# Will this change to a Trainium2 kernel pass its check?

The kernel runs 3 model parts in a row (qformer, siglip, santa) on the 8 cores of one Trainium2 chip. It is written with Tile and Bass and kept as a source tree under src/, which a build step joins into one file. The check builds it, runs it in the instruction-level simulator with the race detector on, and compares the outputs with a reference. The source before the change passes.

## The change

~~~diff
--- a/src/qformer/layer.py
+++ b/src/qformer/layer.py
@@ -14,7 +14,6 @@
             s.wait(engine, biased)
         warm(s, 2, 7)
         turned = selfattn.turn(s, plan)
-        normed = scalars.first_close(s, plan, 7)
         scores, v_0, v_1 = selfattn.project(s, plan, turned)
         evacs = [source.turn(s, plan, 0, 2, "act")]
         exps, v_1 = selfattn.soften(s, plan, scores, v_1)
@@ -27,7 +26,6 @@
         out = [evac() for evac in evacs]
         for mark, bank in zip(out, (2, 3, 7)):
             s.banks([mark], bank)
-        s.banks([normed], 7)
         s.banks(turned, 4, 0, 5)
         s.keep(mixed, plan.mix1)
         s.banks([mixed[0]], 6)
@@ -37,67 +35,73 @@
         s.keep([marks[2]], plan.v, plan.p, plan.pT)
         s.rest(plan.mem, plan.memT, plan.cols_self, *plan.soft.tensors, consts.eye, consts.ones)
     wires.post("mix1", [gather(plan.all1[:, :, :], plan.mix1[:, :], ROWS)])
-def source_rows(kit, plan, stream):
-    with section(kit, "source_rows") as s:
+KEYS = range(0, 4), range(4, 11)
+THIRD = range(0, 8), range(8, 11)
+def source_keys(kit, plan, stream):
+    with section(kit, "source_keys") as s:
         out = [source.turn(s, plan, 2, 4, "act")()]
         started = close.residual(s, FIRST, plan.b_o, plan.x)
         out += [source.turn(s, plan, 3, 0, "dve")(), source.turn_rest(s, plan, 2, 5, "dve")()]
+        columns = scalars.first_close(s, plan, 7)
+        s.wait("pe", *out)
+        part = source.keys(s, plan, 2, KEYS[0])
         touched = touch(s, 3, plan.w_o[:, 5, 0:384])
         source.pair_weights(s, plan, 0, plan.w_ck)
-        gate = s.gate(touched)
-        for mark, bank in zip(out, (4, 0, 5)):
+        gate = s.gate(part)
+        for mark, bank in zip((*out, columns, part, touched), (4, 0, 5, 7, 2, 3)):
             s.banks([mark], bank)
         s.banks([started], *FIRST)
-        s.banks([touched], 3)
         s.keep([started], plan.x, plan.b_o, kit.consts.eye, kit.consts.ones)
         s.rest(plan.mem, plan.memT, plan.w_ck, plan.w_2, plan.w_o, kit.consts.zeros)
     stream.batch("w_cq", gate)
 def first_close(kit, plan, wires, stream):
     with section(kit, "first_close") as s:
         picked = close.pick(s, plan, plan.all1)
+        paired = source.pair_weights(s, plan, 1, plan.w_cv)
         projected = close.project(s, plan, FIRST, plan.mixT, plan.w_o, picked)
         gate, keys = s.gate(projected[1]), []
-        fill = lambda: keys.append(source.keys(s, plan, 2))
-        normed = close.norm(s, plan, FIRST, (0, 3), projected, plan.x1T, plan.cols_a, fill)
+        ahead = lambda: keys.append(source.keep_keys(s, plan, 2, source.keys(s, plan, 2, KEYS[1])))
+        fill = lambda: source.third_head(s, plan, 4, THIRD[0], [paired])
+        normed = close.norm(s, plan, FIRST, (0, 3), projected, plan.x1T, plan.cols_a, fill, ahead)
+        out = source.keep_third(s, plan, 4, source.third_head(s, plan, 4, THIRD[1]))
         s.keep(keys, plan.ck_a)
         s.banks(keys, 2)
+        s.keep(out[:1], plan.ck_b)
+        s.keep(out[1:], plan.v_2)
+        s.banks(out, 4)
         s.keep([normed[2], normed[5]], plan.x1T)
         s.banks([normed[2]], 0)
         s.banks([normed[5]], 3)
         s.banks([normed[2], normed[5]], *FIRST)
         s.keep(picked, plan.all1)
-        s.rest(plan.mixT, plan.xn, plan.w_o, plan.w_ck, plan.memT)
+        s.rest(plan.mixT, plan.xn, plan.w_o, plan.w_ck, plan.w_cv, plan.w_2, plan.memT)
         s.rest(plan.cols_a, *plan.stats.tensors, kit.consts.eye, kit.consts.power)
-        s.banks([warm(s, 2, 5)], 5)
+        s.banks([warm(s, 1, 5)], 5)
     stream.batch("vec2", gate)
     wires.swap("keys a", source.swap(plan, "keys a"))
+    wires.swap("keys b", source.swap(plan, "keys b"))
 SCORES = (4, 5, 6, 7, 0, 1)
 CROSS_MIX = (5, 6)
 def cross_start(kit, plan, wires):
     with section(kit, "cross_start") as s:
-        paired = source.pair_weights(s, plan, 1, plan.w_cv)
         asked = cross.queries(s, plan, 2, ())
+        third = source.turn_back(s, plan, 3)
         scored = cross.scores(s, plan, SCORES, (0, 1), [asked[1]])
-        third_k, third_v = source.third_head(s, plan, 3, paired)
         evacs = [source.values(s, plan, 0, 0, "act"), source.values(s, plan, 2, 1, "dve")]
         tops = [cross.peaks(s, plan, h, SCORES, scored[2 * h : 2 * h + 2]) for h in range(2)]
         exps = cross.exponentials(s, plan, 0, SCORES, tops[:1])
-        keys, values = third_k(), third_v()
-        third = source.turn_back(s, plan, 2, [values])
         out = [evac() for evac in evacs]
-        s.keep([keys], plan.ck_b)
         s.keep([*out, third], plan.cv)
         s.banks(out[:1], 0)
         s.banks(out[1:], 1)
-        s.banks([asked[1], third], 2)
-        s.banks([keys, values], 3)
+        s.banks([asked[1]], 2)
+        s.banks([third], 3)
         s.banks(exps[1:], 4, 5)
         s.banks(tops[1:], 6, 7)
         s.keep([asked[1]], plan.cq_a, plan.cq_b)
         s.keep(exps, plan.cp, plan.soft.sm)
         s.keep([exps[1], tops[1]], plan.soft.nb)
-        s.rest(plan.x1T, plan.w_cq, plan.cols_a, plan.ck_a, plan.v_2, plan.w_2, plan.w_cv, plan.memT, kit.consts.eye)
-    wires.swap("keys b", source.swap(plan, "keys b"))
+        s.rest(plan.x1T, plan.w_cq, plan.cols_a, plan.ck_a, plan.v_2, plan.w_cv, plan.memT, kit.consts.eye)
     wires.swap("values", source.swap(plan, "values"))
 def cross_attention(kit, plan, wires, stream, pack):
     with section(kit, "cross_attention") as s:
--- a/src/qformer/source.py
+++ b/src/qformer/source.py
@@ -11,20 +11,23 @@
     moves = [(spots[:, k, i * 128 : (i + 1) * 128], plan.mem[:, m + i, 8 + k :: K]) for i in range(2) for k in range(3)]
     flipped = flips(s, moves, after)
     return lambda: copy(s, engine, plan.memT[:, 8:11, m * 128 : (m + 2) * 128], spots, [flipped])
-def keys(s, plan, bank):
-    out = s.kit.f32(bank)
-    done = chain(s, out, [(plan.w_ck[:, t, 0:128], plan.memT[:, t, :]) for t in range(K)])
-    return add_col(s, "act", plan.ck_a[:, 0, :], out, plan.cols_a[:, 12:13], [done])
+def keys(s, plan, bank, tiles):
+    pairs = [(plan.w_ck[:, t, 0:128], plan.memT[:, t, :]) for t in tiles]
+    return chain(s, s.kit.f32(bank), pairs, start=0 in tiles, stop=K - 1 in tiles)
+def keep_keys(s, plan, bank, done):
+    return add_col(s, "act", plan.ck_a[:, 0, :], s.kit.f32(bank), plan.cols_a[:, 12:13], [done])
 def pair_weights(s, plan, half, weights):
     return s.op("pool", (), s.kit.pool.tensor_copy, plan.w_2[:, :, 64 * half : 64 * half + 64], weights[:, :, 128:192])
-def third_head(s, plan, bank, paired):
+def third_head(s, plan, bank, tiles, after=()):
+    pairs = [(plan.w_2[:, t, :], plan.memT[:, t, :]) for t in tiles]
+    return chain(s, s.kit.f32(bank), pairs, after, start=0 in tiles, stop=K - 1 in tiles)
+def keep_third(s, plan, bank, done):
     out = s.kit.f32(bank)
-    done = chain(s, out, [(plan.w_2[:, t, :], plan.memT[:, t, :]) for t in range(K)], [paired])
-    k_out = lambda: add_col(s, "dve", plan.ck_b[:, 0, :], out[LOW, :], plan.cols_a[LOW, 13:14], [done])
-    return k_out, lambda: copy(s, "act", plan.v_2[HIGH, :], out[HIGH, :], [done])
-def turn_back(s, plan, bank, after):
+    k_out = add_col(s, "act", plan.ck_b[:, 0, :], out[LOW, :], plan.cols_a[LOW, 13:14], [done])
+    return k_out, copy(s, "dve", plan.v_2[HIGH, :], out[HIGH, :], [done])
+def turn_back(s, plan, bank):
     spots = s.kit.bf16(bank)[:, 0:256].rearrange("p (m n) -> p m n", m=4)
-    flipped = flips(s, [(spots[:, m, :], plan.v_2[HIGH, m * 128 : (m + 1) * 128]) for m in range(4)], after, base=64)
+    flipped = flips(s, [(spots[:, m, :], plan.v_2[HIGH, m * 128 : (m + 1) * 128]) for m in range(4)], base=64)
     return copy(s, "act", plan.cv[:, 0:4, 128:192], spots, [flipped])
 def values(s, plan, m, bank, engine):
     out = s.kit.f32(bank)
--- a/src/schedule.py
+++ b/src/schedule.py
@@ -35,7 +35,7 @@
         start(kit, one, two, three)
         stream.batch("w_o", flight=4)
         qformer.self_attention(kit, one, wires)
-        qformer.source_rows(kit, one, stream)
+        qformer.source_keys(kit, one, stream)
         qformer.first_close(kit, one, wires, stream)
         qformer.cross_start(kit, one, wires)
         qformer.cross_attention(kit, one, wires, stream, two.pack)
@@ -51,8 +51,8 @@
         siglip.hand_over(kit, two, wires, stream, three)
         wires.close()
         wires = Exchange(kit, three.posts(two))
+        santa.columns(kit, three, wires, two.all_xn3T)
         siglip.rows_out(kit, two, wires)
-        santa.columns(kit, three, wires, two.all_xn3T)
         santa.attend(kit, three, wires)
         siglip.output(kit, two)
         santa.finish(kit, three, wires, two.x2_cols)
~~~

## Review

The diff moves key chains, the third-head chain and first_close columns between sections of src/qformer/layer.py and changes a call to close.norm. This read of layer.py, the file of the first hunks, asks which sections, banks and marks surround the moved operations before the change.

~~~text
$ cat -n src/qformer/layer.py | sed -n '1,78p'
1	from src.common.exchange import gather, scatter
2	from src.common.matmul import pace, preload, touch, warm
3	from src.common.order import section
4	from src.qformer import close, cross, fold, mlp, scalars, selfattn, source
5	from src.siglip import config as after
6	ROWS = "R p n -> S p R n"
7	FIRST = (6, 1)
8	def self_attention(kit, plan, wires):
9	    consts = kit.consts
10	    with section(kit, "self_attention") as s:
11	        warm(s, 7, 7)
12	        biased = scalars.self_attention(s, plan, 6)
13	        for engine in ("act", "dve"):
14	            s.wait(engine, biased)
15	        warm(s, 2, 7)
16	        turned = selfattn.turn(s, plan)
17	        normed = scalars.first_close(s, plan, 7)
18	        scores, v_0, v_1 = selfattn.project(s, plan, turned)
19	        evacs = [source.turn(s, plan, 0, 2, "act")]
20	        exps, v_1 = selfattn.soften(s, plan, scores, v_1)
21	        def fill(h):
22	            if h == 0:
23	                evacs.append(source.turn_rest(s, plan, 0, 3, "dve"))
24	            if h == 2:
25	                evacs.append(source.turn(s, plan, 1, 7, "dve"))
26	        marks, turned, mixed = selfattn.mix(s, plan, exps, (v_0, v_1), fill)
27	        out = [evac() for evac in evacs]
28	        for mark, bank in zip(out, (2, 3, 7)):
29	            s.banks([mark], bank)
30	        s.banks([normed], 7)
31	        s.banks(turned, 4, 0, 5)
32	        s.keep(mixed, plan.mix1)
33	        s.banks([mixed[0]], 6)
34	        s.banks([mixed[1]], 1)
35	        s.keep([marks[2]], plan.xs, plan.x, plan.xqT, plan.xsT, plan.w_q, plan.w_k, plan.w_v)
36	        s.keep([marks[2]], plan.q_a, plan.q_b, plan.k_a, plan.k_b)
37	        s.keep([marks[2]], plan.v, plan.p, plan.pT)
38	        s.rest(plan.mem, plan.memT, plan.cols_self, *plan.soft.tensors, consts.eye, consts.ones)
39	    wires.post("mix1", [gather(plan.all1[:, :, :], plan.mix1[:, :], ROWS)])
40	def source_rows(kit, plan, stream):
41	    with section(kit, "source_rows") as s:
42	        out = [source.turn(s, plan, 2, 4, "act")()]
43	        started = close.residual(s, FIRST, plan.b_o, plan.x)
44	        out += [source.turn(s, plan, 3, 0, "dve")(), source.turn_rest(s, plan, 2, 5, "dve")()]
45	        touched = touch(s, 3, plan.w_o[:, 5, 0:384])
46	        source.pair_weights(s, plan, 0, plan.w_ck)
47	        gate = s.gate(touched)
48	        for mark, bank in zip(out, (4, 0, 5)):
49	            s.banks([mark], bank)
50	        s.banks([started], *FIRST)
51	        s.banks([touched], 3)
52	        s.keep([started], plan.x, plan.b_o, kit.consts.eye, kit.consts.ones)
53	        s.rest(plan.mem, plan.memT, plan.w_ck, plan.w_2, plan.w_o, kit.consts.zeros)
54	    stream.batch("w_cq", gate)
55	def first_close(kit, plan, wires, stream):
56	    with section(kit, "first_close") as s:
57	        picked = close.pick(s, plan, plan.all1)
58	        projected = close.project(s, plan, FIRST, plan.mixT, plan.w_o, picked)
59	        gate, keys = s.gate(projected[1]), []
60	        fill = lambda: keys.append(source.keys(s, plan, 2))
61	        normed = close.norm(s, plan, FIRST, (0, 3), projected, plan.x1T, plan.cols_a, fill)
62	        s.keep(keys, plan.ck_a)
63	        s.banks(keys, 2)
64	        s.keep([normed[2], normed[5]], plan.x1T)
65	        s.banks([normed[2]], 0)
66	        s.banks([normed[5]], 3)
67	        s.banks([normed[2], normed[5]], *FIRST)
68	        s.keep(picked, plan.all1)
69	        s.rest(plan.mixT, plan.xn, plan.w_o, plan.w_ck, plan.memT)
70	        s.rest(plan.cols_a, *plan.stats.tensors, kit.consts.eye, kit.consts.power)
71	        s.banks([warm(s, 2, 5)], 5)
72	    stream.batch("vec2", gate)
73	    wires.swap("keys a", source.swap(plan, "keys a"))
74	SCORES = (4, 5, 6, 7, 0, 1)
75	CROSS_MIX = (5, 6)
76	def cross_start(kit, plan, wires):
77	    with section(kit, "cross_start") as s:
78	        paired = source.pair_weights(s, plan, 1, plan.w_cv)
~~~

Layer.py showed that sections close with banks, keep and rest, and that source_rows lists neither cols_a nor w_cv. The name section is imported from src.common.order at line 3; this read asks how keep, banks, rest, gate, wait and op record ordering across and inside sections.

~~~text
$ cat -n src/common/order.py | sed -n '1,80p'
1	from contextlib import contextmanager
2	ENGINES = ("pe", "act", "dve", "pool")
3	RING = 8
4	VECTORS = 3
5	class Lines:
6	    def __init__(self, tc):
7	        names = [*ENGINES, *(f"load{k}" for k in range(RING)), *(f"vec{k}" for k in range(VECTORS))]
8	        self.semaphores = {name: tc.alloc_semaphore(name) for name in names}
9	        self.gate, self.opened = tc.alloc_semaphore("gate"), 0
10	def whole(tensor):
11	    return tensor[tuple(slice(None) for _ in tensor.shape)]
12	class Section:
13	    def __init__(self, kit, lines, done):
14	        self.kit, self.lines, self.done = kit, lines, done
15	        self.count, self.reached, self.first, self.fixed = {}, {}, None, {}
16	        self.engines = {"pe": kit.pe, "act": kit.act, "dve": kit.dve, "pool": kit.pool, "sp": kit.sp}
17	    def mark(self, line, ins, by=1):
18	        ins.then_inc(self.lines[line], by)
19	        self.count[line] = self.count.get(line, 0) + by
20	        self.first = self.first or (line, self.count[line])
21	        return line, self.count[line]
22	    def wait(self, engine, *marks):
23	        for mark in marks:
24	            line, n = mark
25	            if self.reached.get((engine, line), 0) < n:
26	                self.engines[engine].wait_ge(self.lines[line], n)
27	                self.reached[engine, line] = n
28	    def op(self, engine, after, call, *args, **kwargs):
29	        self.wait(engine, *after)
30	        return self.mark(engine, call(*args, **kwargs))
31	    def gate(self, *marks):
32	        self.wait("pool", *marks)
33	        lines = self.kit.lines
34	        self.kit.pool.nop().then_inc(lines.gate, 1)
35	        lines.opened += 1
36	        return lines.opened
37	    def keep(self, marks, *tensors):
38	        for t in tensors:
39	            if id(t) in self.kit.fixed:
40	                self.fixed[id(t)] = t
41	        for line, n in marks:
42	            more = [whole(t) for t in tensors if id(t) not in self.fixed]
43	            self.done.setdefault((self.lines[line], n), []).extend(more)
44	    def rest(self, *tensors):
45	        self.keep([*self.count.items()], *tensors)
46	    def banks(self, marks, *numbers):
47	        self.keep(marks, *(self.kit.arena.banks[k] for k in numbers))
48	@contextmanager
49	def section(kit, name):
50	    done = {}
51	    with kit.tc.tile_critical(name=name, done=done):
52	        s = Section(kit, kit.lines.semaphores, done)
53	        yield s
54	        s.rest()
55	        if s.fixed:
56	            line, n = s.first
57	            done.setdefault((s.lines[line], n), []).extend(whole(t) for t in s.fixed.values())
~~~

The layer.py lines did not show the bodies of the close calls; line 61 passes fill to close.norm, and the diff adds an ahead argument that close.py is not shown to gain. This read asks which parameters norm takes, when it runs them, and which banks it writes.

~~~text
$ cat -n src/qformer/close.py | sed -n '1,70p'
1	from concourse.bass import ds
2	from src.common import rows
3	from src.common.matmul import affine_col, chain, copy, flips
4	from src.common.norm import normalize, shift, statistics
5	from src.qformer import config as c
6	K = c.TILES
7	CHUNKS = rows.cuts(2)
8	def residual(s, banks, bias, x):
9	    rows.start(s, banks, s.kit.consts.ones, bias)
10	    return rows.add(s, banks, s.kit.consts.eye, x)
11	def residual_turned(s, banks, bias, turned):
12	    rows.start(s, banks, s.kit.consts.ones, bias)
13	    for i, bank in enumerate(banks):
14	        mark = turn_back(s, rows.region(s.kit, bank), turned, s.kit.consts.eye, i)
15	    return mark
16	def turn_back(s, out, turned, eye, i):
17	    for t in range(K):
18	        mark = chain(s, out[:, t::K], [(turned[:, t, :], eye[:, 64 * i : 64 * i + 64])], start=False, stop=False)
19	    return mark
20	def pick(s, plan, received):
21	    here = ds(s.kit.half["dve"], 1)
22	    pairs = received[:, :, 0:128].rearrange("p (g t) n -> p t g n", t=2)[:, here, :, :].squeeze(1)
23	    marks = [copy(s, "dve", plan.mixT[:, 0:4, :], pairs)]
24	    thirds = received[:, :, 128:192].rearrange("p (j h t) n -> p t h j n", t=2, h=2)
25	    for h in range(2):
26	        for q in range(2):
27	            at = slice(q * 64, (q + 1) * 64)
28	            marks.append(copy(s, "dve", plan.mixT[h * 64 : (h + 1) * 64, 4:6, at], thirds[at, here, h, :, :].squeeze(1)))
29	    return marks
30	def project(s, plan, banks, mix, w, picked):
31	    outs = [rows.region(s.kit, bank) for bank in banks]
32	    for out, at in zip(outs, CHUNKS):
33	        chain(s, out, [(mix[:, t, :], w[:, t, at]) for t in range(4)], picked[:1], start=False, stop=False)
34	    return [chain(s, out, [(mix[:, t, :], w[:, t, at]) for t in (4, 5)], picked[1:], start=False) for out, at in zip(outs, CHUNKS)]
35	def norm(s, plan, banks, turn_banks, projected, out, columns, fill, ahead=None):
36	    kit, stats = s.kit, plan.stats.view(2, 128)
37	    chunks = [rows.region(kit, bank) for bank in banks]
38	    root, _ = statistics(s, stats, chunks, c.EPS, [[m] for m in projected])
39	    shifted = shift(s, stats, root)
40	    if ahead:
41	        ahead()
42	    ready = [
43	        normalize(s, "dve", stats, plan.xn[:, CHUNKS[0]], chunks[0], [root]),
44	        normalize(s, "act", stats, plan.xn[:, CHUNKS[1]], chunks[1], [shifted]),
45	    ]
46	    fill()
47	    marks = []
48	    for i, engine in enumerate(("dve", "act")):
49	        bank = kit.bf16(turn_banks[i])
50	        spots = [bank[:, t * 128 : (t + 1) * 128] for t in range(3)]
51	        flipped = flips(s, [(spots[t], plan.xn[:, 3 * i + t :: K]) for t in range(3)], ready)
52	        for t in range(3):
53	            k = slice(3 * i + t, 3 * i + t + 1)
54	            gain, bias = columns[:, k], columns[:, slice(K + k.start, K + k.stop)]
55	            marks.append(affine_col(s, engine, out[:, 3 * i + t, :], spots[t], gain, bias, [flipped]))
56	    return marks
~~~

Order.py showed per-section counts starting at zero and keep mapping marks to tensors; close.py lines 35 to 46 showed ahead run between shift and normalize, fill after. The diff moves wires.swap of keys b and reorders schedule.py around Exchange; this read, from the import at layer.py line 1, asks how the exchange orders posts and swaps.

~~~text
$ cat -n src/common/exchange.py | sed -n '1,75p'
1	from concourse import mybir
2	from concourse.libnrt import PhysicalAddress, get_dma_mask_from_physical, logical_to_physical_core_id
3	from src.common.mesh import CORES
4	GROUP = [list(range(CORES))]
5	NODE = 128
6	class Exchange:
7	    def __init__(self, kit, posts):
8	        self.kit, self.posts = kit, posts
9	        shared = [ap for aps in posts.values() for ap in aps]
10	        self.context = kit.tc.collective(replica_groups=GROUP, shared_outs=shared, sems=len(posts))
11	        self.cc = self.context.__enter__()
12	        self.slots = dict(zip(posts, self.cc.sems, strict=True))
13	    def post(self, name, sends):
14	        total = 0
15	        for kind, dst, src, pattern, sizes in sends:
16	            form = {kind: pattern, "sizes": sizes}
17	            total += self.cc.remote_dma_broadcast_einops(dst, src, remote_sem=self.slots[name], **form)
18	        self.cc.wait_inc(self.slots[name], total, acquire=list(self.posts[name]))
19	    def swap(self, name, sends):
20	        for arm in self.kit.tc.SwitchCoreId([mybir.EngineType.Pool], n=NODE):
21	            route = self.route(arm.logical, arm.logical ^ 1)
22	            for dst, src in sends:
23	                self.cc.remote_dma(dst, src, remote_sem=self.slots[name], **route)
24	            total = len(sends) * engines(route)
25	        self.cc.wait_inc(self.slots[name], total, acquire=list(self.posts[name]))
26	    def to_first(self, name, sends):
27	        slot = self.slots[name]
28	        for arm in self.kit.tc.SwitchCoreId([mybir.EngineType.Pool], n=NODE):
29	            rank = arm.logical % CORES
30	            for dst, src in sends(rank):
31	                self.cc.remote_dma(dst, src, remote_sem=slot, **self.route(arm.logical, arm.logical - rank))
32	            if rank == 0:
33	                total = sum(len(sends(r)) * engines(self.route(r, 0)) for r in range(CORES))
34	                self.cc.wait_inc(slot, total, acquire=list(self.posts[name]))
35	    @staticmethod
36	    def route(here, there):
37	        source, target = logical_to_physical_core_id(here), logical_to_physical_core_id(there)
38	        address = PhysicalAddress.from_phys(target)
39	        mask = get_dma_mask_from_physical(source, target)
40	        return {"pid": address.pnc, "routing_id": address.rid, "dma_engine_mask": mask}
41	    def close(self):
42	        self.context.__exit__(None, None, None)
43	def engines(route):
44	    return bin(route["dma_engine_mask"]).count("1")
45	def gather(dst, src, pattern, **sizes):
46	    return "repeat", dst, src, pattern, sizes
47	def scatter(dst, src, pattern, **sizes):
48	    return "rearrange", dst, src, pattern, sizes
~~~

Layer.py and order.py did not show where the moved names live. From the diff, this grep asks where keys b, cols_a, ck_b, v_2, w_2, posts, columns, rows_out and all_xn3T occur in src, so that their placement, writers and readers can be listed.

~~~text
$ grep -rnE 'keys b|cols_a|ck_b|v_2\b|w_2\b|def posts|def columns|def rows_out|santa\.columns|all_xn3T|def first_close' src
src/schedule.py:55:        santa.columns(kit, three, wires, two.all_xn3T)
src/common/matmul.py:18:def columns(s, bank, pieces, out, engine="dve"):
src/qformer/selfattn.py:24:    def columns(out, w, cols, x, **more):
src/qformer/cross.py:11:    a = add_col(s, "dve", plan.cq_a[:, :], out[:, 0:128], plan.cols_a[:, 14:15], [done], scale=c.SCALE)
src/qformer/cross.py:12:    return a, add_col(s, "dve", plan.cq_b[:, :], out[LOW, 128:256], plan.cols_a[LOW, 15:16], scale=c.SCALE)
src/qformer/cross.py:17:    return plan.cq_b[:, :], plan.ck_b[:, :, :]
src/qformer/layer.py:53:        s.rest(plan.mem, plan.memT, plan.w_ck, plan.w_2, plan.w_o, kit.consts.zeros)
src/qformer/layer.py:55:def first_close(kit, plan, wires, stream):
src/qformer/layer.py:61:        normed = close.norm(s, plan, FIRST, (0, 3), projected, plan.x1T, plan.cols_a, fill)
src/qformer/layer.py:70:        s.rest(plan.cols_a, *plan.stats.tensors, kit.consts.eye, kit.consts.power)
src/qformer/layer.py:88:        s.keep([keys], plan.ck_b)
src/qformer/layer.py:99:        s.rest(plan.x1T, plan.w_cq, plan.cols_a, plan.ck_a, plan.v_2, plan.w_2, plan.w_cv, plan.memT, kit.consts.eye)
src/qformer/layer.py:100:    wires.swap("keys b", source.swap(plan, "keys b"))
src/qformer/layer.py:123:        mixed = selfattn.finish_mix(s, CROSS_MIX, marks, plan.cols_a[:, 16:18], plan.mix2)
src/qformer/layer.py:131:        s.keep([scored[1]], plan.cq_b, plan.ck_b)
src/qformer/layer.py:133:        s.rest(plan.cp, plan.cols_a)
src/qformer/layer.py:186:def rows_out(kit, plan, wires):
src/qformer/source.py:17:    return add_col(s, "act", plan.ck_a[:, 0, :], out, plan.cols_a[:, 12:13], [done])
src/qformer/source.py:19:    return s.op("pool", (), s.kit.pool.tensor_copy, plan.w_2[:, :, 64 * half : 64 * half + 64], weights[:, :, 128:192])
src/qformer/source.py:22:    done = chain(s, out, [(plan.w_2[:, t, :], plan.memT[:, t, :]) for t in range(K)], [paired])
src/qformer/source.py:23:    k_out = lambda: add_col(s, "dve", plan.ck_b[:, 0, :], out[LOW, :], plan.cols_a[LOW, 13:14], [done])
src/qformer/source.py:24:    return k_out, lambda: copy(s, "act", plan.v_2[HIGH, :], out[HIGH, :], [done])
src/qformer/source.py:27:    flipped = flips(s, [(spots[:, m, :], plan.v_2[HIGH, m * 128 : (m + 1) * 128]) for m in range(4)], after, base=64)
src/qformer/source.py:39:    keys = plan.ck_a if name == "keys a" else plan.ck_b
src/qformer/plan.py:32:        after = {"memT": bf(128, c.SOURCE_TILES, c.OWN), "w_2": bf(128, c.SOURCE_TILES, 128), "v_2": bf(128, c.OWN)}
src/qformer/plan.py:33:        self.memT, self.w_2, self.v_2 = lay("a1", after).values()
src/qformer/plan.py:44:        self.ck_a, self.ck_b, self.cv = lay(
src/qformer/plan.py:45:            "kv", {"ck_a": bf(128, 2, c.OWN), "ck_b": bf(64, 2, c.OWN), "cv": bf(128, 8, c.COLS)}
src/qformer/plan.py:82:    def posts(self):
src/qformer/plan.py:85:            "keys b": [self.ck_b[:, 1, :]],
src/qformer/scalars.py:15:def first_close(s, plan, bank):
src/qformer/scalars.py:17:    done = columns(s, bank, [*norm(plan.g_a, plan.b_a), *heads(*rows, at=12)], plan.cols_a)
src/qformer/scalars.py:18:    s.keep([done], plan.g_a, plan.b_a, *rows, plan.cols_a)
src/santa/layer.py:7:def columns(kit, plan, wires, received):
src/santa/plan.py:34:    def posts(self, before):
src/siglip/layer.py:81:    wires.post("xn3", [gather(plan.all_xn3T[:, :, :], plan.xn3T[:, :], "R p n -> S p R n")])
src/siglip/layer.py:85:def rows_out(kit, plan, wires):
src/siglip/plan.py:30:            **lay("wire", {"xn3T": bf(128, 256), "all_xn3T": bf(128, 8, 256), "x2_cols": bf(128, 256),
src/siglip/plan.py:44:    def posts(self, before):
src/siglip/plan.py:49:            "xn3": [self.all_xn3T[:, :, :]],
~~~

Exchange.py lines 13 to 25 showed each post waiting on its own slot; grep put ck_b and v_2 in qformer/plan.py and all_xn3T in siglip/plan.py line 30. Following schedule.py line 55, this read asks what siglip rows_out at layer.py line 85 posts, reads and keeps, since santa.columns now precedes it.

~~~text
$ cat -n src/siglip/layer.py | sed -n '60,125p'
60	        s.rest(kit.consts.eye, kit.consts.power, kit.consts.eye4, kit.consts.ones, kit.consts.ones4, kit.consts.zeros)
61	    wires.post("parts3", [scatter(plan.parts[:, :], plan.part[:, :], "R (S r) n -> S (R r) n")])
62	def hand_over(kit, plan, wires, stream, next_plan):
63	    with section(kit, "siglip_fold") as s:
64	        preload(s, kit.ACT.Exp)
65	        turned = keys_ahead.turn_keys(s, next_plan, (0, 1), (6, 7))
66	        pace(s, 3, 0)
67	        summed, rows = fold.rows(s, plan, (3, 4, 2))
68	        gate = s.gate(summed[0])
69	        s.keep(summed[2:], plan.parts)
70	        pace(s, 11, 1)
71	        keys = keys_ahead.keep_keys(s, next_plan, turned, "act")
72	        done = fold.hand_over(s, plan, 5, after.EPS, rows)
73	        s.keep([done], plan.xn3T)
74	        s.keep(rows, plan.y1)
75	        s.banks(rows, 3, 4, 2)
76	        s.banks([done], 5)
77	        s.banks(keys, 6, 7)
78	        s.rest(plan.y1, plan.wide, next_plan.k, next_plan.kT, *plan.stats.tensors[:4])
79	        s.rest(kit.consts.fold, kit.consts.eye, kit.consts.power)
80	    stream.batch("w_q of santa", gate)
81	    wires.post("xn3", [gather(plan.all_xn3T[:, :, :], plan.xn3T[:, :], "R p n -> S p R n")])
82	    with section(kit, "siglip_widen") as s:
83	        s.keep([fold.widen(s, plan)], plan.y1_wide, plan.y1)
84	    wires.post("cols3", [scatter(plan.x2_cols[:, :], plan.y1_wide[:, :], "R r (S n) -> S (R r) n")])
85	def rows_out(kit, plan, wires):
86	    wires.post("y1", [gather(plan.all_y1[:, :, :, :], plan.y1[:, :], "R (t r) n -> S t R r n", t=2)])
87	def output(kit, plan):
88	    kit.sp.dma_start(kit.outs[1][:, :], plan.all_y1[:, :, :, :].rearrange("t R r n -> (t R r) n"))
~~~

The siglip lines showed that rows_out posts a gather of plan.y1 into plan.all_y1 on slot y1, after widen at line 83. santa.columns from src/santa/layer.py line 7 now comes first, so this read asks what columns writes, and which of its memory or banks could be that of y1 or all_y1.

~~~text
$ cat -n src/santa/layer.py | sed -n '1,60p'
1	from src.common.exchange import gather, scatter
2	from src.common.matmul import pace, touch, warm
3	from src.common.order import section
4	from src.santa import attention, close, project
5	from src.santa.plan import distances
6	ROWS = "R p n -> S p R n"
7	def columns(kit, plan, wires, received):
8	    with section(kit, "santa_project") as s:
9	        blank = s.op("pool", (), kit.pool.memset, plan.q[:, :, :], 0.0)
10	        columns = s.op("pool", (), kit.pool.tensor_copy, plan.norm[:, :, :], plan.norm16[:, :, :])
11	        joined = project.join(s, plan)
12	        distances(s, plan)
13	        turned = attention.turn_keys(s, plan, (2, 3, 4, 5), (0, 1, 6, 7))
14	        keys = attention.keep_keys(s, plan, turned, "act")
15	        pace(s, 2, 3)
16	        project.start(s, plan)
17	        arrived = project.arrive(s, plan, received, columns)
18	        sent = project.project(s, plan, arrived, joined)
19	        s.keep([sent], plan.sent)
20	        s.keep([blank], plan.q)
21	        s.banks(keys, 0, 1, 6, 7)
22	        s.banks([sent], 2, 3)
23	        s.rest(received, plan.hT, plan.w, plan.w_kv, plan.b, plan.k, plan.kT, plan.norm, plan.norm16)
24	        s.rest(kit.consts.eye, kit.consts.ones)
25	    wires.post("qkv", [scatter(plan.received[:, :, :], plan.sent[:, :], "R (S b) n -> S b R n")])
26	def attend(kit, plan, wires):
27	    with section(kit, "santa_attention") as s:
28	        attention.start_scores(s, plan)
29	        pace(s, 4, 0)
30	        *ready, values = attention.spread(s, plan)
31	        warm(s, 2, 0)
32	        scored = attention.scores(s, plan, ready)
33	        exps, last, mixed = attention.attend(s, plan, scored, values)
34	        s.keep([mixed], plan.mix)
35	        s.banks([mixed], 0, 3, 4)
36	        s.banks([exps[1]], 5, 6)
37	        s.banks([last], 7)
38	        s.rest(plan.received, plan.q, plan.k_row, plan.kT, plan.v, plan.p, plan.pT, plan.own, plan.far)
39	        s.rest(*plan.soft.tensors, kit.consts.eye)
40	    wires.post("mix", [gather(plan.all_mix[:, :, :], plan.mix[:, :], ROWS)])
41	def finish(kit, plan, wires, x):
42	    with section(kit, "santa_close") as s:
43	        close.residual(s, plan, x)
44	        touch(s, 2, plan.w_o[:, 15, :])
45	        pace(s, 5, 2)
46	        done = close.project(s, plan)
47	        s.keep([done], plan.y2)
48	        s.banks([done], 1, 2)
49	        s.rest(x, plan.all_mix, plan.w_o, plan.b_o, kit.consts.eye, kit.consts.ones)
50	    wires.to_first("y2", lambda rank: [(plan.all_y2[:, rank, :], plan.y2[:, :])])
51	def output(kit, plan):
52	    kit.sp.dma_start(kit.outs[2][:, :].rearrange("p (R n) -> p R n", R=8), plan.all_y2[:, :, :])
~~~

The santa lines showed columns using received, hT, w, plan.norm and banks, with y1 and all_y1 unnamed, but placement was not shown. Grep put all_xn3T in src/siglip/plan.py line 30; this read asks whether all_y1, y1 and all_xn3T share bytes, and which posts this plan lists.

~~~text
$ cat -n src/siglip/plan.py | sed -n '8,58p'
8	        bf = lambda *shape: (list(shape), BF16)
9	        lay = kit.line_up
10	        for name, tensor in {
11	            **lay("a4", {f"w_{n}": bf(128, c.TILES, c.COLS) for n in "qkv"}),
12	            **lay("a2", {"s_w_o": bf(128, c.TILES, c.DIM)}),
13	            **lay("a1", {"s_w_up": bf(128, c.TILES, c.HIDDEN)}),
14	            **lay("a0", {"s_w_down": bf(128, c.HIDDEN_TILES, c.DIM)}),
15	            **lay(
16	                "act",
17	                {
18	                    "hT": bf(128, c.TILES, c.POSITIONS),
19	                    "s_q": bf(c.HEAD, c.HEADS, c.POSITIONS),
20	                    "s_k": bf(c.HEAD, c.HEADS, c.POSITIONS),
21	                    "s_v": bf(128, 2, 3 * c.HEAD),
22	                    "s_p": bf(128, 4, c.POSITIONS),
23	                    "s_pT": bf(128, c.HEADS, 2, c.POSITIONS),
24	                },
25	            ),
26	            **lay("kv", {"s_xn": bf(128, c.DIM), "hmT": bf(128, c.TILES, c.HALF), "s_hid": bf(128, c.HIDDEN_TILES, c.HALF)}),
27	            **lay("row", {"x": bf(128, c.ONCE), "x1": bf(128, c.DIM), "wide": bf(16, 2048)}),
28	            **lay("wire", {"s_mix_a": bf(128, 8, c.HALF), "s_mix_b": bf(c.THIN, 8, c.HALF), "s_all_a": bf(128, 8, c.HALF),
29	                           "s_all_b": bf(128, c.HALF), "s_part": bf(128, c.DIM), "s_parts": bf(128, c.DIM)}, at=22080),
30	            **lay("wire", {"xn3T": bf(128, 256), "all_xn3T": bf(128, 8, 256), "x2_cols": bf(128, 256),
31	                           "y1_wide": bf(16, 2048), "y1": bf(32, c.DIM)}),
32	        }.items():
33	            setattr(self, name.removeprefix("s_"), tensor)
34	        self.all_y1 = kit.nc.dram_tensor("all_y1", [2, 8, 16, c.DIM], BF16)
35	        self.pack = Pack(kit, "pack", vec_at, c.PACKED)
36	        at = vec_at + Pack.size(sum(c.PACKED.values()))
37	        vectors = {"s_b_o": bf(1, c.DIM), "s_b_down": bf(1, c.DIM)}
38	        vectors |= {"s_norm_a16": bf(128, 2, c.TILES), "s_norm_a": ([128, 2, c.TILES], F32)}
39	        self.b_o, self.b_down, self.norm_a16, self.norm_a = lay("vec", vectors, at).values()
40	        at += 2 * 2 * c.DIM + 64 + 96
41	        self.soft = Soft(kit, "ss", "vec", at, 128, 4)
42	        self.stats = Stats(kit, "sn", "vec", at + Soft.size(4), 128, 6)
43	        self.end = at + Soft.size(4) + Stats.size(6)
44	    def posts(self, before):
45	        return {
46	            "y0": [before.all_y0[:, :, :]],
47	            "mix3": [self.all_a[:, :, :], self.all_b[:, :]],
48	            "parts3": [self.parts[:, :]],
49	            "xn3": [self.all_xn3T[:, :, :]],
50	            "cols3": [self.x2_cols[:, :]],
51	        }
~~~

Siglip/plan.py lines 30 to 34 put y1 in the wire region after xn3T, all_xn3T, x2_cols and y1_wide, while all_y1 is a DRAM tensor. Santa columns writes plan.sent, per santa/layer.py line 19; this read asks where src/santa/plan.py, found by grep for posts, places sent, norm, hT and received, and lists y1.

~~~text
$ cat -n src/santa/plan.py | sed -n '1,60p'
1	from src.common.arena import BF16, F32
2	from src.common.softmax import Soft
3	from src.santa import config as c
4	class Plan:
5	    def __init__(self, kit, vec_at):
6	        bf = lambda *shape: (list(shape), BF16)
7	        lay = kit.line_up
8	        for name, tensor in {
9	            **lay("a4", {"t_w": bf(128, c.TILES, c.COLS + 2 * c.THIN)}),
10	            **lay("a2", {"w_kv": bf(128, 2, c.TILES, c.THIN)}),
11	            **lay("a3", {"t_k": bf(128, 6, 5, 128), "t_v": bf(128, c.BLOCK, 3, 128)}),
12	            **lay("act", {"t_kT": bf(128, c.BLOCK, c.KEYS), "t_w_o": bf(128, c.TILES, c.COLS)}),
13	            **lay("kv", {"t_hT": bf(128, c.TILES, c.ROWS), "t_q": bf(128, c.BLOCK, 32), "k_row": bf(c.BLOCK, 128)}),
14	            **lay("row", {"t_p": bf(128, 2, c.KEYS), "t_pT": bf(128, 3, c.BLOCK * c.HEADS), "far": bf(2, 6, c.KEYS)}),
15	            **lay(
16	                "wire",
17	                {
18	                    "t_sent": bf(c.ROWS, c.COLS + 2 * c.THIN),
19	                    "received": bf(c.BLOCK, 8, c.COLS + 2 * c.THIN),
20	                    "t_mix": bf(128, c.HEADS * c.BLOCK),
21	                    "t_all_mix": bf(128, 8, c.HEADS * c.BLOCK),
22	                    "t_y2": bf(c.ROWS, c.COLS),
23	                },
24	                at=22080,
25	            ),
26	            **lay("out", {"t_all_y2": bf(c.ROWS, 8, c.COLS)}),
27	        }.items():
28	            setattr(self, name.removeprefix("t_"), tensor)
29	        rows = {"t_b": bf(1, c.COLS + 2 * c.THIN), "t_b_o": bf(1, c.COLS)}
30	        rows |= {"t_norm16": bf(128, 2, c.TILES), "t_norm": ([128, 2, c.TILES], F32)}
31	        rows |= {"own": bf(2, 32), "own32": ([2, 32], F32)}
32	        self.b, self.b_o, self.norm16, self.norm, self.own, self.own32 = lay("vec", rows, vec_at).values()
33	        self.soft = Soft(kit, "sa", "vec", vec_at + 2048, 128, 2)
34	    def posts(self, before):
35	        return {
36	            "y1": [before.all_y1[:, :, :, :]],
37	            "qkv": [self.received[:, :, :]],
38	            "mix": [self.all_mix[:, :, :]],
39	            "y2": [self.all_y2[:, :, :]],
40	        }
41	def constants(s, plan):
42	    pool = s.kit.pool
43	    own = plan.own32[:, :].rearrange("p (j g) -> p j g", j=2)
44	    blank = s.op("pool", (), pool.memset, own, 0.0)
45	    select = {"out": own, "in_": own, "compare_op": s.kit.ALU.not_equal, "fill": 1.0, "base": 0}
46	    made = s.op("pool", [blank], pool.affine_select, **select, pattern=[[-1, 2], [0, 16]], channel_multiplier=1)
47	    done = s.op("pool", [made], pool.tensor_copy, plan.own[:, :], plan.own32[:, :])
48	    s.keep([done], plan.own, plan.own32)
49	def distances(s, plan):
50	    pool, new = s.kit.pool, plan.far[:, :, c.PAST :]
51	    s.op("pool", (), pool.memset, plan.far[:, :, : c.PAST], 0.0)
52	    blank = s.op("pool", (), pool.memset, new, c.FAR)
53	    select = {"out": new, "in_": new, "compare_op": s.kit.ALU.not_equal, "fill": 0.0, "base": 0}
54	    select |= {"pattern": [[2, 6], [-1, c.BLOCK]], "channel_multiplier": 1}
55	    s.keep([s.op("pool", [blank], pool.affine_select, **select)], plan.far)
~~~

Santa/plan.py put sent at offset 22080 of wire, lists y1 in posts, and has no tensor in the low wire part. Open: pair_weights of w_cv now sits ahead of the gate for vec2 (diff, first_close). This grep asks which batch loads w_cv, where batch and chain are defined, and where the loads and a1 tensors are placed.

~~~text
$ grep -rnE 'w_cv|w_cq|"vec2"|def batch|def chain|def add_col|class Stream|flight|lay\("a1"|"a1"|fixed|w_ck"|def heads|line_up' src
src/schedule.py:36:        stream.batch("w_o", flight=4)
src/schedule.py:63:    return [*loads[:at], ("vec2", None, vectors), *loads[at:]]
src/schedule.py:78:    kit.fixed = {id(t) for t in kit.consts.read_only}
src/common/norm.py:10:        self.tensors = list(kit.line_up(zone, {f"{name}_{k}": f32(n) for k, n in sizes}, at).values())
src/common/kit.py:15:        self.place, self.line_up = self.arena.place, self.arena.line_up
src/common/kit.py:17:        self.fixed = set()
src/common/arena.py:8:    "a1": 22528,
src/common/arena.py:36:    def line_up(self, zone, items, at=0):
src/common/stream.py:2:class Stream:
src/common/stream.py:5:    def batch(self, until, gate=None, flight=RING):
src/common/stream.py:22:                    if len(started) >= flight:
src/common/stream.py:23:                        s.wait("sp", started[-flight])
src/common/order.py:15:        self.count, self.reached, self.first, self.fixed = {}, {}, None, {}
src/common/order.py:39:            if id(t) in self.kit.fixed:
src/common/order.py:40:                self.fixed[id(t)] = t
src/common/order.py:42:            more = [whole(t) for t in tensors if id(t) not in self.fixed]
src/common/order.py:55:        if s.fixed:
src/common/order.py:57:            done.setdefault((s.lines[line], n), []).extend(whole(t) for t in s.fixed.values())
src/common/consts.py:7:        at = kit.line_up(
src/common/matmul.py:4:def chain(s, out, pairs, after=(), start=True, stop=True, each=None):
src/common/matmul.py:25:def add_col(s, engine, out, in_, col, after=(), scale=None):
src/common/matmul.py:36:    if s.kit.fixed:
src/common/softmax.py:8:        placed = kit.line_up(zone, {f"{name}_{k}": ([rows, n], F32) for k in ("nb", "sm", "rc")}, at)
src/qformer/cross.py:10:        done = chain(s, at, [(plan.w_cq[:, t, cols], plan.x1T[:, t, :]) for t in range(c.TILES)])
src/qformer/layer.py:54:    stream.batch("w_cq", gate)
src/qformer/layer.py:72:    stream.batch("vec2", gate)
src/qformer/layer.py:78:        paired = source.pair_weights(s, plan, 1, plan.w_cv)
src/qformer/layer.py:99:        s.rest(plan.x1T, plan.w_cq, plan.cols_a, plan.ck_a, plan.v_2, plan.w_2, plan.w_cv, plan.memT, kit.consts.eye)
src/qformer/source.py:33:        done = chain(s, out[:, i * 128 : (i + 1) * 128], [(plan.memT[:, t, at], plan.w_cv[:, t, 0:128]) for t in range(K)])
src/qformer/plan.py:8:        lay = kit.line_up
src/qformer/plan.py:33:        self.memT, self.w_2, self.v_2 = lay("a1", after).values()
src/qformer/plan.py:34:        self.w_ck, self.w_cv, self.w_o, self.w_co = lay(
src/qformer/plan.py:37:                "w_ck": bf(128, c.SOURCE_TILES, c.COLS),
src/qformer/plan.py:38:                "w_cv": bf(128, c.SOURCE_TILES, c.COLS),
src/qformer/plan.py:47:        self.w_cq, self.mixT, self.xn, self.x1T, self.x2T, self.hid, self.cq_a, self.cq_b = lay(
src/qformer/plan.py:50:                "w_cq": bf(128, c.TILES, c.COLS),
src/qformer/plan.py:65:        placed = kit.line_up(
src/qformer/plan.py:99:        for name, tensor in kit.line_up("vec", items, at).items():
src/qformer/scalars.py:3:def heads(*rows, at=0):
src/qformer/loads.py:13:    yield load(by_blocks, "w_ck")
(45 lines in all)
~~~

Grep showed chain taking start and stop at matmul.py line 4, v_2 in a1 and w_ck loaded at src/qformer/loads.py line 13, but the capped list did not show where w_cv is loaded. This read of loads.py asks whether w_cv precedes or follows w_o and w_cq, which decides the batch that first_close waits on.

~~~text
$ cat -n src/qformer/loads.py | sed -n '1,40p'
1	from src.common.stream import by_blocks, by_rows, row
2	from src.qformer import config as c
3	def early_vectors(kit, plan):
4	    ins = kit.ins
5	    rows = lambda *names: [row(getattr(plan, name), ins["qformer_" + name]) for name in names]
6	    return rows("b_k", "b_q", "b_v"), rows("b_ck", "g_a", "b_a", "b_cq", "b_cv", "b_o")
7	def source(kit, plan):
8	    ins = kit.ins
9	    load = lambda order, name: order(name, getattr(plan, name), ins["qformer_" + name])
10	    yield "x", plan.xs, [(plan.xs[:, :, :], ins["qformer_x"].rearrange("(i p) n -> p i n", p=128))]
11	    yield from (load(by_blocks, name) for name in ("w_k", "w_q", "w_v"))
12	    yield load(by_blocks, "mem")
13	    yield load(by_blocks, "w_ck")
14	    yield "w_o", plan.w_o, mix_rows(plan.w_o, ins["qformer_w_o"])
15	    yield load(by_blocks, "w_cv")
16	    yield load(by_blocks, "w_cq")
17	    yield "w_co", plan.w_co, mix_rows(plan.w_co, ins["qformer_w_co"])
18	    yield load(by_blocks, "w_up")
19	    yield load(by_rows, "w_down")
20	def late_vectors(kit, plan, pack):
21	    ins = kit.ins
22	    yield from pack.load_flat("b_up", ins["qformer_b_up"])
23	    for name in ("b_co", "b_down", "g_m", "b_m", "g_c", "b_c"):
24	        yield row(getattr(plan, name), ins["qformer_" + name])
25	def mix_rows(dst, src):
26	    grouped = src.rearrange("(g j) n -> j g n", j=c.COLS)
27	    pairs = src.rearrange("(j h r) n -> h r j n", h=2, r=c.COLS)
28	    return [
29	        (dst[:, 0:4, :], grouped[0:128, :, :]),
30	        (dst[0:64, 4:6, :], pairs[0, 128:192, :, :]),
31	        (dst[64:128, 4:6, :], pairs[1, 128:192, :, :]),
32	    ]
~~~

Loads.py put w_cv between w_o and w_cq, so the batch up to w_cq, whose gate source_keys opens, likely carries it. Still open are ck_b and v_2, now written in first_close. This read of src/qformer/plan.py, around grep's lines 32 to 50, asks which tensors share their bytes and in which order posts are listed.

~~~text
$ cat -n src/qformer/plan.py | sed -n '10,89p'
10	            "act",
11	            {
12	                "xs": bf(128, 2, c.DIM),
13	                "x": bf(128, c.DIM),
14	                "xqT": bf(128, c.TILES, c.HALF),
15	                "w_q": bf(128, c.TILES, c.COLS),
16	                "w_k": bf(128, c.TILES, c.COLS),
17	                "w_v": bf(128, c.TILES, c.COLS),
18	                "xsT": bf(128, c.TILES, c.POSITIONS),
19	                "q_a": bf(128, c.HALF),
20	                "q_b": bf(64, c.HALF),
21	                "k_a": bf(128, c.POSITIONS),
22	                "k_b": bf(64, c.POSITIONS),
23	                "v": bf(128, 2, c.COLS),
24	                "p": bf(128, c.HEADS, c.POSITIONS),
25	                "pT": bf(128, c.HEADS * 2, c.HALF),
26	            },
27	        ).items():
28	            setattr(self, name, tensor)
29	        wide = {"cp": bf(128, c.HEADS, c.SOURCE), "cpT": bf(128, c.HEADS * 8, c.HALF)}
30	        self.cp, self.cpT = lay("act", wide, at=3 * c.DIM * 2).values()
31	        self.mem = kit.place("mem", "a0", 0, [128, 4, c.SOURCE_DIM])
32	        after = {"memT": bf(128, c.SOURCE_TILES, c.OWN), "w_2": bf(128, c.SOURCE_TILES, 128), "v_2": bf(128, c.OWN)}
33	        self.memT, self.w_2, self.v_2 = lay("a1", after).values()
34	        self.w_ck, self.w_cv, self.w_o, self.w_co = lay(
35	            "a2",
36	            {
37	                "w_ck": bf(128, c.SOURCE_TILES, c.COLS),
38	                "w_cv": bf(128, c.SOURCE_TILES, c.COLS),
39	                "w_o": bf(128, c.TILES, c.DIM),
40	                "w_co": bf(128, c.TILES, c.DIM),
41	            },
42	        ).values()
43	        self.w_up, self.w_down = lay("a3", {"w_up": bf(128, c.TILES, c.HIDDEN), "w_down": bf(128, c.TILES, c.DIM)}).values()
44	        self.ck_a, self.ck_b, self.cv = lay(
45	            "kv", {"ck_a": bf(128, 2, c.OWN), "ck_b": bf(64, 2, c.OWN), "cv": bf(128, 8, c.COLS)}
46	        ).values()
47	        self.w_cq, self.mixT, self.xn, self.x1T, self.x2T, self.hid, self.cq_a, self.cq_b = lay(
48	            "row",
49	            {
50	                "w_cq": bf(128, c.TILES, c.COLS),
51	                "mixT": bf(128, c.TILES, c.HALF),
52	                "xn": bf(128, c.DIM),
53	                "x1T": bf(128, c.TILES, c.HALF),
54	                "x2T": bf(128, c.TILES, c.HALF),
55	                "hid": bf(128, c.TILES, c.HALF),
56	                "cq_a": bf(128, c.HALF),
57	                "cq_b": bf(64, c.HALF),
58	            },
59	        ).values()
60	        self.rows, self.wide = lay("act", {"rows0": ([32, c.DIM], F32), "wide0": bf(32, c.NEXT)}, at=12288).values()
61	        self.wire(kit)
62	        self.vectors(kit)
63	    def wire(self, kit):
64	        bf = lambda *shape: (list(shape), BF16)
65	        placed = kit.line_up(
66	            "wire",
67	            {
68	                "mix1": bf(128, c.COLS),
69	                "all1": bf(128, 8, c.COLS),
70	                "mix2": bf(128, c.COLS),
71	                "all2": bf(128, 8, c.COLS),
72	                "part": bf(128, c.DIM),
73	                "parts": bf(128, c.DIM),
74	                "xn0T": bf(128, 32 * c.NEXT // 128),
75	                "all_xn0T": bf(128, 8, 32 * c.NEXT // 128),
76	                "y0": bf(32, c.DIM),
77	                "all_y0": bf(128, 2, c.DIM),
78	            },
79	        )
80	        for name, tensor in placed.items():
81	            setattr(self, name, tensor)
82	    def posts(self):
83	        return {
84	            "keys a": [self.ck_a[:, 1, :]],
85	            "keys b": [self.ck_b[:, 1, :]],
86	            "values": [self.cv[:, 4:8, :]],
87	            "mix1": [self.all1[:, :, :]],
88	            "mix2": [self.all2[:, :, :]],
89	            "parts": [self.parts[:, :]],
~~~

Qformer/plan.py lines 30 to 59 placed ck_b after ck_a in kv and v_2 after w_2 in a1, each with no other qformer tile at the same offset. Unread remain stream.py, the columns helper in matmul.py and the entry of the collective. Does the check confirm that the reordered sections stay ordered?

## Verdict

1. Change: the first key tiles and cols_a move to source_keys; the remaining keys stay in first_close, now run through ahead, and the third head moves there; keys b is swapped earlier; santa.columns precedes rows_out.
2. Bank 2 stays open across two sections. The diff marks it with part; s.wait("pe", *out) guards memT; the second chain stops at tile K-1, and keep_keys waits on it. Closed.
3. close.norm already has ahead (close.py 35-46); it adds an act wait on PE work that waits on nothing later. Closed.
4. Bank 4: the third head waits on paired; keep_third waits on its last chain; both evacuations mark bank 4, ck_b and v_2. Bank 3 passes to turn_back under normed[5]. Closed.
5. w_cv is now needed before the vec2 gate. loads.py 14-16 puts it before w_cq, whose batch is gated in source_keys, so no cycle is seen; stream.py was not read.
6. Placement: ck_b and v_2 share no bytes with first_close tiles (plan.py 32-59). Swap slots are separate (exchange.py 12-25; posts, 84-85).
7. y1 follows qkv. sent starts at 22080 of wire, y1 is in the low part, all_y1 is DRAM. The weightiest risk is the collective's entry, unread and open; it likely holds.

Forecast: passes.

## The check

~~~text
tile_stack_qformer_siglip_santa.py: 40 modules, 1851 lines
Relative error of output 0 in the simulator: 4.841e-03
Relative error of output 1 in the simulator: 5.891e-03
Relative error of output 2 in the simulator: 6.660e-03
1 passed
~~~

## What the pass rests on

The check passed, so the reordered sections stay ordered. The diff's line s.wait("pe", *out) in source_keys guards the early read of memT. This read of src/qformer/source.py asks what waits the turn moves carry, which engine evacuates each part of memT, and which slices the first key tiles read.

~~~text
$ cat -n src/qformer/source.py | sed -n '1,45p'
1	from src.common.matmul import add_col, chain, copy, flips
2	from src.qformer import config as c
3	K = c.SOURCE_TILES
4	LOW, HIGH = slice(0, 64), slice(64, 128)
5	def turn(s, plan, m, bank, engine, after=()):
6	    spots = s.kit.bf16(bank).rearrange("p (k n) -> p k n", k=8)
7	    flipped = flips(s, [(spots[:, k, :], plan.mem[:, m, k::K]) for k in range(8)], after)
8	    return lambda: copy(s, engine, plan.memT[:, 0:8, m * 128 : (m + 1) * 128], spots, [flipped])
9	def turn_rest(s, plan, m, bank, engine, after=()):
10	    spots = s.kit.bf16(bank)[:, : 6 * 128].rearrange("p (k n) -> p k n", k=3)
11	    moves = [(spots[:, k, i * 128 : (i + 1) * 128], plan.mem[:, m + i, 8 + k :: K]) for i in range(2) for k in range(3)]
12	    flipped = flips(s, moves, after)
13	    return lambda: copy(s, engine, plan.memT[:, 8:11, m * 128 : (m + 2) * 128], spots, [flipped])
14	def keys(s, plan, bank, tiles):
15	    pairs = [(plan.w_ck[:, t, 0:128], plan.memT[:, t, :]) for t in tiles]
16	    return chain(s, s.kit.f32(bank), pairs, start=0 in tiles, stop=K - 1 in tiles)
17	def keep_keys(s, plan, bank, done):
18	    return add_col(s, "act", plan.ck_a[:, 0, :], s.kit.f32(bank), plan.cols_a[:, 12:13], [done])
19	def pair_weights(s, plan, half, weights):
20	    return s.op("pool", (), s.kit.pool.tensor_copy, plan.w_2[:, :, 64 * half : 64 * half + 64], weights[:, :, 128:192])
21	def third_head(s, plan, bank, tiles, after=()):
22	    pairs = [(plan.w_2[:, t, :], plan.memT[:, t, :]) for t in tiles]
23	    return chain(s, s.kit.f32(bank), pairs, after, start=0 in tiles, stop=K - 1 in tiles)
24	def keep_third(s, plan, bank, done):
25	    out = s.kit.f32(bank)
26	    k_out = add_col(s, "act", plan.ck_b[:, 0, :], out[LOW, :], plan.cols_a[LOW, 13:14], [done])
27	    return k_out, copy(s, "dve", plan.v_2[HIGH, :], out[HIGH, :], [done])
28	def turn_back(s, plan, bank):
29	    spots = s.kit.bf16(bank)[:, 0:256].rearrange("p (m n) -> p m n", m=4)
30	    flipped = flips(s, [(spots[:, m, :], plan.v_2[HIGH, m * 128 : (m + 1) * 128]) for m in range(4)], base=64)
31	    return copy(s, "act", plan.cv[:, 0:4, 128:192], spots, [flipped])
32	def values(s, plan, m, bank, engine):
33	    out = s.kit.f32(bank)
34	    for i in range(2):
35	        at = slice((m + i) * 128, (m + i + 1) * 128)
36	        done = chain(s, out[:, i * 128 : (i + 1) * 128], [(plan.memT[:, t, at], plan.w_cv[:, t, 0:128]) for t in range(K)])
37	    spots = out[:, 0:256].rearrange("p (i n) -> p i n", i=2)
38	    return lambda: copy(s, engine, plan.cv[:, m : m + 2, 0:128], spots, [done])
39	def swap(plan, name):
40	    if name == "values":
41	        return [(plan.cv[:, 4:8, :], plan.cv[:, 0:4, :])]
42	    keys = plan.ck_a if name == "keys a" else plan.ck_b
43	    return [(keys[:, 1, :], keys[:, 0, :])]
~~~

Source.py lines 5 to 16 showed turn evacuating memT tiles 0 to 7, turn_rest tiles 8 to 10, and keys reading all rows of tiles 0 to 3 without a wait of its own. This read of src/common/matmul.py asks whether columns or flips put any wait on PE that would also order those reads.

~~~text
$ cat -n src/common/matmul.py | sed -n '1,60p'
1	from concourse import mybir
2	ALU = mybir.AluOpType
3	ACT = mybir.ActivationFunctionType
4	def chain(s, out, pairs, after=(), start=True, stop=True, each=None):
5	    s.wait("pe", *after)
6	    last = len(pairs) - 1
7	    for i, (lhs_t, rhs) in enumerate(pairs):
8	        if each:
9	            s.wait("pe", each[i])
10	        ins = s.kit.pe.matmul(out, lhs_t, rhs, start=start and i == 0, stop=stop and i == last)
11	    return s.mark("pe", ins)
12	def flips(s, moves, after=(), base=0):
13	    s.wait("pe", *after)
14	    for out, in_ in moves:
15	        rows = slice(base, base + in_.shape[0])
16	        ins = s.kit.pe.transpose(out, in_, s.kit.consts.eye[rows, rows])
17	    return s.mark("pe", ins)
18	def columns(s, bank, pieces, out, engine="dve"):
19	    kit = s.kit
20	    for col, first, row in pieces:
21	        spot = kit.f32(bank)[first : first + row.shape[1], col : col + 1]
22	        ins = kit.pe.matmul(spot, row, kit.consts.ones[:, 0:1], start=True, stop=True)
23	    made = s.mark("pe", ins)
24	    return copy(s, engine, out[:, :], kit.f32(bank)[:, : out.shape[1]], [made])
25	def add_col(s, engine, out, in_, col, after=(), scale=None):
26	    if engine == "act":
27	        return s.op("act", after, s.kit.act.activation, out, in_, ACT.Identity, bias=col)
28	    call = s.engines[engine].tensor_scalar
29	    if scale is None:
30	        return s.op(engine, after, call, out, in_, col, None, ALU.add)
31	    return s.op(engine, after, call, out, in_, col, scale, ALU.add, ALU.mult)
32	def preload(s, func, after=()):
33	    consts = s.kit.consts
34	    mark = s.op("act", after, s.kit.act.activation, consts.spill[:, :], consts.zeros[:, 0:1], func)
35	    s.keep([mark], consts.spill)
36	    if s.kit.fixed:
37	        s.keep([mark], consts.zeros)
38	    return mark
39	def warm(s, n, bank):
40	    zeros = s.kit.consts.zeros
41	    for _ in range(n):
42	        ins = s.kit.pe.matmul(s.kit.f32(bank), zeros[:, :128], zeros[:, :], start=True, stop=True)
43	    mark = s.mark("pe", ins)
44	    s.keep([mark], zeros)
45	    return mark
46	def touch(s, bank, weights):
47	    zeros, n = s.kit.consts.zeros, weights.shape[1]
48	    return chain(s, s.kit.f32(bank)[:, :n], [(zeros[:, :128], weights)])
49	PAUSE = 400
50	def pace(s, rounds, bank):
51	    kit, zeros = s.kit, s.kit.consts.zeros
52	    if s.count.get("pe"):
53	        s.wait("pe", ("pe", s.count["pe"]))
54	    kit.pe.nop(cycle_cnt=1)
55	    for k in range(rounds):
56	        ins = kit.pe.matmul(kit.f32(bank), zeros[:, :128], zeros[:, :], start=True, stop=True)
57	        if k < rounds - 1:
58	            kit.pe.nop(cycle_cnt=PAUSE)
59	    paced = s.mark("pe", ins)
60	    s.banks([paced], bank)
~~~

The source.py lines showed no wait on PE ahead of the first key tiles. From the diff's call scalars.first_close, this grep of src/qformer/scalars.py asks what matrices and waits the columns step hands to PE and DVE between the turns and those tiles.

~~~text
$ grep -rnE . src/qformer/scalars.py
1:from src.common.matmul import columns
2:from src.qformer import config as c
3:def heads(*rows, at=0):
4:    pieces = []
5:    for i, row in enumerate(rows):
6:        third = row[:, 128:192]
7:        pieces += [(at + 2 * i, 0, row[:, 0:128]), (at + 2 * i + 1, 0, third), (at + 2 * i + 1, 64, third)]
8:    return pieces
9:def norm(gain, bias):
10:    return [(i * c.TILES + k, 0, row[:, k :: c.TILES]) for i, row in enumerate((gain, bias)) for k in range(c.TILES)]
11:def self_attention(s, plan, bank):
12:    done = columns(s, bank, heads(plan.b_q, plan.b_k, plan.b_v), plan.cols_self)
13:    s.keep([done], plan.b_q, plan.b_k, plan.b_v)
14:    return done
15:def first_close(s, plan, bank):
16:    rows = plan.b_ck, plan.b_cq, plan.b_cv
17:    done = columns(s, bank, [*norm(plan.g_a, plan.b_a), *heads(*rows, at=12)], plan.cols_a)
18:    s.keep([done], plan.g_a, plan.b_a, *rows, plan.cols_a)
19:    return done
20:def second_close(s, plan, bank):
21:    done = columns(s, bank, norm(plan.g_c, plan.b_c), plan.cols_c, "act")
22:    s.keep([done], plan.g_c, plan.b_c, plan.cols_c)
23:    return done
~~~

The diff's close.residual call runs rows.start and rows.add, as close.py lines 8 to 10 showed, without saying how many operations. This grep of src/common/rows.py asks whether either adds a wait on ACT or DVE for PE.

~~~text
$ grep -rnE . src/common/rows.py
1:from src.common.matmul import chain, copy
2:CHUNK = 384
3:def cuts(n):
4:    return [slice(i * CHUNK, (i + 1) * CHUNK) for i in range(n)]
5:def region(kit, bank, rows=128):
6:    return kit.f32(bank)[:rows, :CHUNK]
7:def start(s, banks, ones, bias):
8:    for bank, at in zip(banks, cuts(len(banks))):
9:        mark = chain(s, region(s.kit, bank), [(ones[:, :128], bias[:, at])], stop=False)
10:    return mark
11:def add(s, banks, eye, x, after=(), cols=None):
12:    for bank, at in zip(banks, cols or cuts(len(banks))):
13:        mark = chain(s, region(s.kit, bank), [(eye[:, :], x[:, at])], after, start=False, stop=False)
14:    return mark
15:def fold(s, banks, parts):
16:    kit, chunks = s.kit, cuts(len(banks))
17:    return [chain(s, region(kit, bank, 32), [(kit.consts.fold[:, :], parts[:, at])]) for bank, at in zip(banks, chunks)]
18:def evacuate(s, engines, banks, out, after, rows=128):
19:    chunks = zip(engines, banks, cuts(len(banks)), after)
20:    return [copy(s, engine, out[:, at], region(s.kit, bank, rows), [mark]) for engine, bank, at, mark in chunks]
~~~

The columns, flips and rows lines put no ACT, DVE or Pool wait on PE ahead of the memT reads, and third_head waits for Pool through the paired argument alone in its call. Order.py line 51 calls kit.tc.tile_critical, and layer.py opens its blocks through section; this grep of lib/concourse/tile.py asks what entry into such a block waits for on each engine.

~~~text
$ grep -rnE critical lib/concourse/tile.py
(library or docs, not printed)
~~~

The lib/concourse/tile.py hits did not show what each engine waits for on entry, so that stays open. The diff's fill line passes paired to the first third_head chain, and third_head passes it to chain's wait on PE. Without it, does the check name a race on w_2 between PE and Pool?

The paired mark makes PE wait until Pool has copied columns 128 to 192 of w_cv into columns 64 to 128 of w_2. The change moves that copy into first_close, where third_head multiplies w_2 by memT as fill. With the mark gone, no wait in first_close ahead of that first chain orders its reads of w_2 after Pool's write: the gate makes Pool wait for PE, not the reverse. PE has project and the later key tiles ahead, so the copy likely ends first in time, and the race detector should report unordered accesses.

~~~diff
--- a/src/qformer/layer.py
+++ b/src/qformer/layer.py
@@ -61,7 +61,7 @@
         projected = close.project(s, plan, FIRST, plan.mixT, plan.w_o, picked)
         gate, keys = s.gate(projected[1]), []
         ahead = lambda: keys.append(source.keep_keys(s, plan, 2, source.keys(s, plan, 2, KEYS[1])))
-        fill = lambda: source.third_head(s, plan, 4, THIRD[0], [paired])
+        fill = lambda: source.third_head(s, plan, 4, THIRD[0])
         normed = close.norm(s, plan, FIRST, (0, 3), projected, plan.x1T, plan.cols_a, fill, ahead)
         out = source.keep_third(s, plan, 4, source.third_head(s, plan, 4, THIRD[1]))
         s.keep(keys, plan.ck_a)
~~~

Data race: the build should pass, and the simulator's race detector should stop the run with RaceCondition on w_2, between the Pool tensor_copy of pair_weights and a PE matmul of third_head, in first_close.

~~~text
tile_stack_qformer_siglip_santa.py: 40 modules, 1851 lines
E   concourse.bass_interp.WorkerRaceCondition: Worker process crashed during simulation: 1 (exit code 1), 2 (exit code 1), 3 (exit code 1), 4 (exit code 1), 5 (exit code 1), 6 (exit code 1), 7 (exit code 1), 8 (exit code 1)
E   Worker 1 raised bass_rust.RaceCondition: Single-core race (core 0)
E   READ(timed_kernel/w_2_124) without proper synchronization with prior op WRITE(timed_kernel/w_2_124) which is Pool instruction #14, but this READ is only synchronized with Pool instructions through #13.
E   Prior Instruction I-616 :  PL TensorCopy wait:S[pe]>=34 out=[dt.bfloat16@timed_kernel/w_2_124_set+64:[[1408, 128], [128, 11], [1, 64]]] in=[dt.bfloat16@timed_kernel/w_cv_127_set+128:[[2112, 128], [192, 11], [1, 64]]]  update:S[pool]++1 layer=timed_kernel
E   Current Instruction I-660 :  PE Matmult out=[dt.float32@bank4_set:[[512, 128], [1, 512]]] in=[dt.bfloat16@timed_kernel/memT_123_set:[[5632, 128], [1, 512]], dt.bfloat16@timed_kernel/w_2_124_set:[[1408, 128], [1, 128]]] start_tensor_calc=True stop_tensor_calc=False tile_size=(128, 128) tile_position=(0, 0)  layer=timed_kernel
E   Prior WRITE AP: PhysicalAccessPattern(ap=[[1408, 128], [128, 11], [1, 64]], offset=64, dtype=dt.bfloat16, dynamic_ap_info=None, memref='timed_kernel/w_2_124', memsetref='timed_kernel/w_2_124_set', shape_register=None, bass_ap=None)
E   Current READ AP: PhysicalAccessPattern(ap=[[1408, 128], [1, 128]], offset=0, dtype=dt.bfloat16, dynamic_ap_info=None, memref='timed_kernel/w_2_124', memsetref='timed_kernel/w_2_124_set', shape_register=None, bass_ap=None)
E   Shadow view of prior WRITE:383
E   Shadow view of current READ:436
E   Prior Instruction Traceback:
E     File "test_sim_stack_qformer_siglip_santa.py", line 1161, in test_tile_stack_qformer_siglip_santa
E       _rtest()
E     File "test_sim_stack_qformer_siglip_santa.py", line 867, in test_tile_stack_qformer_siglip_santa
E       _ret = tile_stack_qformer_siglip_santa_kernel(tc, ins, outs)
E     File "src/main.py:6, in tile_stack_qformer_siglip_santa_kernel
E       schedule__run(tc, ins, outs)
E     File "src/schedule.py:39, in schedule__run
E       qformer_layer__first_close(kit, one, wires, stream)
E     File "src/qformer/layer.py:60, in qformer_layer__first_close
E       paired = qformer_source__pair_weights(s, plan, 1, plan.w_cv)
E     File "src/qformer/source.py:20, in qformer_source__pair_weights
E       return s.op("pool", (), s.kit.pool.tensor_copy, plan.w_2[:, :, 64 * half : 64 * half + 64], weights[:, :, 128:192])
E     File "src/common/order.py:30, in op
E       return self.mark(engine, call(*args, **kwargs))
E   Current Instruction Traceback:
E     File "test_sim_stack_qformer_siglip_santa.py", line 1161, in test_tile_stack_qformer_siglip_santa
E       _rtest()
E     File "test_sim_stack_qformer_siglip_santa.py", line 867, in test_tile_stack_qformer_siglip_santa
E       _ret = tile_stack_qformer_siglip_santa_kernel(tc, ins, outs)
E     File "src/main.py:6, in tile_stack_qformer_siglip_santa_kernel
E       schedule__run(tc, ins, outs)
E     File "src/schedule.py:39, in schedule__run
E       qformer_layer__first_close(kit, one, wires, stream)
E     File "src/qformer/layer.py:65, in qformer_layer__first_close
E       normed = qformer_close__norm(s, plan, qformer_layer__FIRST, (0, 3), projected, plan.x1T, plan.cols_a, fill, ahead)
E     File "src/qformer/close.py:46, in qformer_close__norm
E       fill()
E     File "src/qformer/layer.py:64, in <lambda>
E       fill = lambda: qformer_source__third_head(s, plan, 4, qformer_layer__THIRD[0])
E     File "src/qformer/source.py:23, in qformer_source__third_head
...
E     File "src/common/matmul.py:10, in common_matmul__chain
E       ins = s.kit.pe.matmul(out, lhs_t, rhs, start=start and i == 0, stop=stop and i == last)
E   caused by RuntimeError: in instruction I-660: OpDebugInfo(OpDebugInfoData { op_name: None, tensorizer_id: None, filename: Some("tile_stack_qformer_siglip_santa.py"), lineno: Some(264), bass_funcname: Some("common_matmul__chain"), kernel_name: Some("test_tile_stack_qformer_siglip_santa:timed_kernel"), 
E   (The other workers' errors are in this exception's `raised`, and on stderr.)
1 failed
~~~

## Why

In the changed src/qformer/layer.py, first_close has Pool copy the third-head columns of w_cv into w_2, and the first third_head chain receives that copy's mark, paired. In src/common/matmul.py, chain passes the mark to s.wait, which makes PE wait on semaphore pool. The changed kernel passed. With paired removed from that call, worker 1 raised RaceCondition: PE's read of w_2 was synchronized with Pool instructions through #13, while the write was #14. That bears out this one wait; the runs do not isolate the wait before the early key chain, bank 2 staying open across sections, the earlier keys b swap, or santa.columns before rows_out. In the versions shown, the w_2 product held where its first chain carried the mark of the w_cv copy, and raced where that mark was dropped.

Read before the verdict: src/qformer/layer.py:1-78, src/common/order.py:1-80, src/qformer/close.py:1-70, src/common/exchange.py:1-75, src/siglip/layer.py:60-125, src/santa/layer.py:1-60, src/siglip/plan.py:8-58, src/santa/plan.py:1-60, src/qformer/loads.py:1-40, src/qformer/plan.py:10-89.
